# Will this change to a Trainium2 kernel pass its check?

The kernel runs 3 model parts in a row (loftr, citri, dsdec) on the 8 cores of one Trainium2 chip. It is written with Tile and Bass and kept as a source tree under src/, which a build step joins into one file. The check builds it, runs it in the instruction-level simulator with the race detector on, and compares the outputs with a reference. The source before the change passes.

## The change

~~~diff
--- a/src/citri/down.py
+++ b/src/citri/down.py
@@ -3,7 +3,7 @@
 from src.citri.plan import WDOWN
 from src.common import stream
 from src.common.gemm import block, product
-from src.common.ops import AF, OP, spread
+from src.common.ops import AF, OP
 W, BANK = 14, 5
 def begin(k, n):
     a = k.a
@@ -24,6 +24,7 @@
         if o == 0:
             stream.wait(nc.tensor, k, WDOWN)
             nc.tensor.wait_ge(k.small.bdown, 16)
+            nc.tensor.wait_ge(k.act, act)
             for i in range(8):
                 nc.tensor.matmul(out[i], a.brow[:, i // 4, i % 4 * 128:i % 4 * 128 + 128], a.pat[:], start=i == 0, stop=False, skip_group_check=True)
         elif o > 1:
@@ -43,15 +44,6 @@
         nc.scalar.wait_ge(k.pe, n.pe + i + 1)
         nc.scalar.activation(out=a.psend[:, o, :], in_=out, func=AF.Identity, bias=a.vc2[:, at:at + 1]).then_inc(k.act, 1)
     return n._replace(pe=n.pe + len(blocks), act=n.act + len(blocks))
-def rest(k, n):
-    pool, a = k.nc.gpsimd, k.a
-    pool.wait_ge(k.dve, n.dve)
-    pool.wait_ge(k.pair.parts, HALF)
-    pool.tensor_tensor(a.yT[:], a.precv[:], spread(a.gl[:, 2, :], 2, 128), OP.mult).then_inc(k.pool, 1)
-    pool.wait_ge(k.pool, n.pool + 1)
-    z = a.yT[:].rearrange("p (h b) t -> p h b t", h=2)
-    pool.tensor_tensor(z, z, spread(a.y0o[:], 1, 2), OP.add).then_inc(k.pool, 1)
-    return n._replace(pool=n.pool + 2)
 def own(k, n, blocks):
     for o in blocks:
         ins = product(k, k.a.f32(6 + o // 4)[:, o % 4 * 128:o % 4 * 128 + 128], ((block(k.a.wdown, i, o), k.a.hid2[:, i, 0, 0:128]) for i in range(8)))
@@ -59,11 +51,20 @@
             ins.then_inc(k.pe, 1)
             n = n._replace(pe=n.pe + 1)
     return n
-def gated(k, n, pe, pool):
+def scaled(k, n, pe):
+    for o in range(8):
+        k.nc.scalar.wait_ge(k.pe, pe - 1 + o // 4)
+        k.nc.scalar.mul(k.a.yT[:, o, :], k.a.f32(6 + o // 4)[:, o % 4 * 128:o % 4 * 128 + 128], k.a.gl[:, 2, o:o + 1]).then_inc(k.act, 1)
+    return n._replace(act=n.act + 8)
+def gated(k, n, act):
     nc, a = k.nc, k.a
-    nc.vector.wait_ge(k.pool, pool)
+    nc.vector.wait_ge(k.pair.parts, HALF)
     for o in range(8):
-        nc.vector.wait_ge(k.pe, pe - 1 + o // 4)
-        nc.vector.scalar_tensor_tensor(a.y1T[:, o, :], a.f32(6 + o // 4)[:, o % 4 * 128:o % 4 * 128 + 128], a.gl[:, 2, o:o + 1], a.yT[:, o, :], OP.mult, OP.add).then_inc(k.dve, 1)
-    return n._replace(dve=n.dve + 8)
+        nc.vector.scalar_tensor_tensor(a.y1T[:, o, :], a.precv[:, o, :], a.gl[:, 2, o:o + 1], a.y0o[:, o % 4, :], OP.mult, OP.add).then_inc(k.dve, 1)
+    nc.vector.wait_ge(k.act, act)
+    for h in range(2):
+        s = slice(4 * h, 4 * h + 4)
+        nc.vector.wait_ge(k.dve, n.dve + 4 * h + 4)
+        nc.vector.tensor_tensor(a.y1T[:, s, :], a.y1T[:, s, :], a.yT[:, s, :], OP.add).then_inc(k.dve, 1)
+    return n._replace(dve=n.dve + 10)
 
--- a/src/citri/load.py
+++ b/src/citri/load.py
@@ -10,6 +10,7 @@
 def taps(k, n):
     k.nc.tensor.wait_ge(k.small.taps, 16)
     k.nc.tensor.wait_ge(k.act, n.act)
+    k.nc.tensor.wait_ge(k.dve, n.dve)
     return consts.turn(k, n, k.a.vr2, 88, 7, k.a.vc2[:, 0:88])
 def columns(k, n):
     k.nc.tensor.wait_ge(k.small.citri, 112)
--- a/src/citri/out.py
+++ b/src/citri/out.py
@@ -1,7 +1,7 @@
 def turn(k, n, dve, mark):
     nc, a = k.nc, k.a
     for b in range(8):
-        nc.tensor.wait_ge(k.dve, dve - 7 + b)
+        nc.tensor.wait_ge(k.dve, dve - 1 + b // 4)
         ins = nc.tensor.transpose(a.bf(6)[:, b * 128:b * 128 + 128], a.y1T[:, b, :], a.ident[:])
     ins.then_inc(k.pe, 1)
     nc.scalar.wait_ge(k.pe, n.pe + 1)
--- a/src/citri/plan.py
+++ b/src/citri/plan.py
@@ -1,8 +1,8 @@
-WUP, WDOWN, WSQ, WEX = 4, 6, 7, 8
+WUP, WDOWN, WSQ, WEX = 11, 13, 14, 15
 DENSE = (
-    "ones10 vc2 diag wup wdown wsq wex vr3 vc3 csb cs turn ub mu2 c2 c2q rs3 gb2 hid2 pat wq3 qs qpad whose "
+    "ones10 vc2 diag wup wdown wsq wex vr3 vc3 csb cs turn ub mu2 c2 c2q rs3 gb2 hid2 pat wq3 rot lat2 lat3 lat4 lat5 latT2 qs qpad whose "
 )
 PAIR = (
-    "ident brow pat y0o gb2 h3p psend vc2 wup wdown wsq ysb wgate wupg wuk wukT wkv lat0 lat1 lat2 lat3 lat4 lat5 rot latT0 latT1 "
+    "ident brow pat y0o gb2 h3p psend vc2 wdown wsq ysb wuk wukT wkv lat3 lat4 lat5 latT3 latT4 latT5 "
 )
 
--- a/src/common/arena.py
+++ b/src/common/arena.py
@@ -47,18 +47,18 @@
 ]
 W1 = [("wk", [128, 4, 512], BF), ("wv", [128, 4, 512], BF), ("wq", [128, 4, 512], BF), ("wo", [128, 4, 512], BF)]
 W1B = [("wdown", [128, 8, 1024], BF)]
+W1C = [("wupg", [128, 16, 384], BF)]
 W2 = [("wmup", [128, 4, 1024], BF), ("wmdown", [128, 8, 512], BF)]
 W2B = [("wgate", [128, 16, 384], BF), ("hidall", [128, 8, 144], BF), ("fall", [128, 8, 96], BF)]
 W3 = [("wup", [128, 8, 1024], BF)]
 W3B = [(f"wuv{b}", [128, 2048], BF) for b in range(4)]
-W4 = [("wupg", [128, 16, 384], BF)]
+W4 = [(f"latT{b}", [128, 4, 512], BF) for b in range(3)]
 DIAG = [("diag", [128, 8, 11, 128], BF)]
-DIAGB = [(f"latT{b}", [128, 4, 512], BF) for b in range(6)]
-OWN = [("wq3", [128, 16, 384], BF), ("wsq", [128, 8, 128], BF), ("wex", [128, 1024], BF), *((f"lat{b}", [128, 4, 512], BF) for b in range(6)),
+DIAGB = [("wq3", [128, 16, 384], BF), ("wo3", [128, 16, 256], BF)]
+DIAGC = [("wdown3", [128, 24, 256], BF)]
+OWN = [*((f"latT{b}", [128, 4, 512], BF) for b in range(3, 6)), ("wsq", [128, 8, 128], BF), ("wex", [128, 1024], BF), *((f"lat{b}", [128, 4, 512], BF) for b in range(6)),
        ("rot", [128, 6, 4, 64], BF),
        ("wkv", [128, 16, 72], BF), ("wuk", [128, 4, 2, 128], BF), ("wukT", [128, 2, 512], BF)]
-LATE = [("wdown3", [128, 24, 256], BF)]
-LATE2 = [("wo3", [128, 16, 256], BF)]
 def plan():
     spots, marks = {}, {}
     def put(mark, base, items, room=None):
@@ -75,15 +75,16 @@
     put("act3b", c, ACT3B, 12832)
     e = put("w1", d, W1)
     put("w1b", d, W1B, e - d)
+    put("w1c", d, W1C, e - d)
     f = put("w2", e, W2)
     put("w2b", e, W2B, f - e)
     h = put("w3", f, W3)
     put("w3b", f, W3B, h - f)
     f = put("w4", h, W4)
-    g = max(put("diag", f, DIAG), put("diagb", f, DIAGB))
+    g = put("diag", f, DIAG)
+    put("diagb", f, DIAGB, g - f)
+    put("diagc", f, DIAGC, 12288)
     put("own", g, OWN)
-    put("late", g, LATE, 12288)
-    put("late2", spots["rot"][0], LATE2, 9472)
     return spots, marks
 class Arena:
     def __init__(self, nc):
--- a/src/common/exchange.py
+++ b/src/common/exchange.py
@@ -1,7 +1,9 @@
 from src.common.cores import CHIP_ARMS, engines, target
 EVERY = [list(range(8))]
-def broadcast(tc, *moves):
+def broadcast(tc, *moves, before=None):
     with tc.collective(replica_groups=EVERY, shared_outs=[dst for dst, _, _ in moves], sems=len(moves)) as cc:
+        if before:
+            before()
         incs = [cc.remote_dma_broadcast_einops(dst, src, remote_sem=recv, **pattern) for (dst, src, pattern), recv in zip(moves, cc.sems)]
         for (dst, _, _), recv, inc in zip(moves, cc.sems, incs):
             cc.wait_inc(recv, inc, acquire=[dst])
--- a/src/dsdec/cache.py
+++ b/src/dsdec/cache.py
@@ -13,7 +13,7 @@
         for h in range(2):
             k.nc.tensor.wait_ge(*((k.dve, dve) if h else (k.act, act)))
             if h == 0:
-                stream.wait(k.nc.tensor, k, LAT + first + i)
+                stream.wait(k.nc.tensor, k, LAT[first + i])
             cols = [slice(128 * (2 * h + c), 128 * (2 * h + c) + 128) for c in range(2)]
             transposes.turn(k, pair[h], ((k.a.lat[first + i][:, j, cols[c]], c * 512 + j * 128) for c in range(2) for j in range(4))).then_inc(k.pe, 1)
     return n._replace(pe=n.pe + 2 * len(banks))
--- a/src/dsdec/load.py
+++ b/src/dsdec/load.py
@@ -4,18 +4,17 @@
     return tile[:, :, 0:352], k.ins["dsdec_w_" + name].rearrange("(b p) c -> p b c", p=128), ()
 def values(k, b):
     return k.a.wuv[b][:], k.ins["dsdec_w_uv"].rearrange("(b p) h e -> p b (h e)", p=128)[:, b], ()
-def second(k):
-    a, ins = k.a, k.ins
-    return [(a.wq3[:], ins["dsdec_w_q"].rearrange("(b p) c -> p b c", p=128), ()), (a.wuk[:], ins["dsdec_w_uk"].rearrange("(b p) h e -> p b h e", p=128), ()),
-            *(cache(k, b) for b in range(2))]
-def rest(k):
-    return [*(cache(k, b) for b in range(2, 6)), (k.a.rot[:], k.ins["dsdec_rot_past"].rearrange("b (p j) c -> p b j c", p=128), ())]
+def keys(k):
+    return k.a.wuk[:], k.ins["dsdec_w_uk"].rearrange("(b p) h e -> p b h e", p=128), ()
+def second(k, conv):
+    return [(k.a.wq3[:], k.ins["dsdec_w_q"].rearrange("(b p) c -> p b c", p=128), ((k.pe, conv),)),
+            (k.a.rot[:], k.ins["dsdec_rot_past"].rearrange("b (p j) c -> p b j c", p=128), ())]
 def latent(k):
     k.nc.sync.dma_start(out=k.a.wkv[:], in_=k.ins["dsdec_w_kv"].rearrange("(b p) c -> p b c", p=128)).then_inc(k.small.latent, 16)
 def third(k):
-    return [columns_of(k, k.a.wgate, "gate"), columns_of(k, k.a.wupg, "up")]
+    return [*(values(k, b) for b in range(4)), columns_of(k, k.a.wgate, "gate")]
 def fourth(k):
-    return [*(values(k, b) for b in range(4)), (k.a.wo3[:], k.ins["dsdec_w_o"].rearrange("(b p) c -> p b c", p=128), ())]
+    return [(k.a.wo3[:], k.ins["dsdec_w_o"].rearrange("(b p) c -> p b c", p=128), ()), columns_of(k, k.a.wupg, "up")]
 def sixth(k):
     w = k.ins["dsdec_w_down"].rearrange("(r i) c -> i r c", r=8)
     t = k.a.wdown3[:].rearrange("p (r o) c -> p r o c", o=3)
--- a/src/dsdec/plan.py
+++ b/src/dsdec/plan.py
@@ -1,11 +1,10 @@
-WQ, WUK, LAT, ROT, WGATE, WUP, WUV, WO, WDOWN = 9, 10, 11, 17, 18, 19, 20, 24, 25
+LAT, WUK, WQ, ROT, WUV, WGATE, WO, WUP, WDOWN = (1, 2, 3, 5, 6, 7), 8, 16, 17, 18, 22, 23, 24, 25
 GATE = (
-    "ident eps e2r sq sqb vc2 gl wex x3f x3 x3q xg vc3 r3 r3c ones10 wq3 wkv qn qr turn wukT rot rotT lat2 lat3 lat4 lat5 latT2 latT3 latT4 latT5 wgate wupg "
-    "wdown hid2 precv yT y0o y1T "
+    "ident eps e2r sq sqb vc2 gl wex x3f x3 x3q xg vc3 r3 r3c ones10 wq3 wkv qn qr turn wukT rot rotT wuv0 wuv1 wuv2 wuv3 wgate wdown hid2 precv yT y0o y1T "
 )
 ATTEND = (
     "ones5 ident eps qall qpad kvall latn lsq gc krt turn latT0 latT1 latT2 latT3 latT4 latT5 rotT newT P smx dg PT whose pn PTn lat0 lat1 lat2 lat3 lat4 lat5 ctxT wuv0 wuv1 wuv2 "
-    "wuv3 wo3 fall "
+    "wuv3 wo3 wupg fall "
 )
 PROJECT = (
     "ones5 wo3 mixall "
--- a/src/dsdec/query.py
+++ b/src/dsdec/query.py
@@ -57,7 +57,7 @@
     nc.vector.wait_ge(k.pe, n.pe + 2)
     nc.vector.tensor_copy(qs[0:64, 8:10], a.f32(0)[0:64, 0:96].rearrange("p (i s b) -> p i s b", i=2, s=8)).then_inc(mark, 1)
     return n._replace(pe=n.pe + 2)
-def scatter(k):
+def scatter(k, before):
     exchange.broadcast(k.tc, (k.a.kvall[:], k.a.kvs[:], dict(rearrange="R (S b) c -> S b R c")),
-                       (k.a.qall[:].rearrange("p r i b -> p r (i b)"), k.a.qs[:].rearrange("p s i b -> p (s i b)"), dict(rearrange="R p (S f) -> S p R f")))
+                       (k.a.qall[:].rearrange("p r i b -> p r (i b)"), k.a.qs[:].rearrange("p s i b -> p (s i b)"), dict(rearrange="R p (S f) -> S p R f")), before=before)
 
--- a/src/dsdec/vectors.py
+++ b/src/dsdec/vectors.py
@@ -35,8 +35,7 @@
         for i in range(3):
             k.nc.vector.memset(a.whose[32 * i:32 * i + 32, t, 3 * t + i:3 * t + i + 1], 1.0).then_inc(k.dve, 1)
     return n._replace(dve=n.dve + 7, pool=n.pool + 2)
-def pads(k, n):
-    for t in (k.a.wgate, k.a.wupg):
-        k.nc.gpsimd.memset(t[:, :, 352:384], 0.0).then_inc(k.pool, 1)
-    return n._replace(pool=n.pool + 2)
+def pad(k, n, w):
+    k.nc.gpsimd.memset(w[:, :, 352:384], 0.0).then_inc(k.pool, 1)
+    return n._replace(pool=n.pool + 1)
 
--- a/src/loftr/load.py
+++ b/src/loftr/load.py
@@ -1,6 +1,7 @@
 import concourse.bass as bass
 from src.citri import load as citri
 from src.common import consts, stream
+from src.dsdec import load as cache
 from src.dsdec import vectors as dsdec
 from src.loftr.plan import WQ
 def weights(k, *names):
@@ -28,7 +29,7 @@
     bias(sp, k.small.loftr, 3, "b_o")
     consts.rows(sp, k.small.loftr, a.vr1b, [ins["loftr_" + v] for v in ("g_m", "b_m", "b_mup", "b_mdown")])
     sp.wait_ge(k.small.values, 32)
-    stream.run(k, WQ, weights(k, "w_q", "w_o"))
+    stream.run(k, WQ, [*weights(k, "w_q"), *(cache.cache(k, b) for b in range(2))])
     citri.vectors(k)
     dsdec.vectors(k)
 def columns(k, n):
--- a/src/loftr/plan.py
+++ b/src/loftr/plan.py
@@ -1,7 +1,7 @@
-WQ, WO, WMUP, WMDOWN = range(4)
+WQ, WO, WMUP, WMDOWN = 0, 4, 9, 10
 STATE = (
-    "ident ones5 ones10 ones11 e0 eps edge x vr1 vr1b brow vc1 xh st1 mv1 rs1 hT neg ek kk vv qT sn sd wk wv wq wo vr2 vr2b vc2 gl vr3 "
-    "gc csb "
+    "ident ones5 ones10 ones11 e0 eps edge x vr1 vr1b brow vc1 xh st1 mv1 rs1 hT neg ek kk vv qT sn sd wk wv wq vr2 vr2b vc2 gl vr3 "
+    "gc csb lat0 lat1 latT0 latT1 "
 )
 DENSE = (
     "ident e0 eps edge sall sn sd qT neg mixT x brow wo x1b ones5 mu1 c1 c1q rs2 h2 gb1 vc1 wmup hid1 wmdown y0c y0o "
--- a/src/schedule.py
+++ b/src/schedule.py
@@ -28,23 +28,28 @@
         n = kv.activate(k, n, p.pe)
         n = kv.state(k, n, k.mark.state)
         n = query.project(k, n)
+        n = cache.latents(k, n, 0, ((2, 3, 0), (6, 7, 0)))
         n = load2.taps(k, n)
         n = load2.columns(k, n)
         n = load.columns(k, n)
         n = consts.means(k, n)
         n = state.blank(k, n)
-        consts.warm(k, 3, 24)
         close(k, n, "state")
     return n
 def second(k, n):
     a = k.a
-    with section(k, "dense", "0123", plan1.DENSE + plan2.DENSE, ("h3", 1, "h3 wuk lat0 lat1", "4567"), ("y0r", 3, "y0r")):
+    with section(k, "dense", "0123", plan1.DENSE + plan2.DENSE, ("h3", 1, "h3 wuk", "4567"), ("y0r", 3, "y0r")):
         stream.behind(k, 1)
         n = vectors.columns(k, n)
         n = mlp.bias(k, n)
         n = norm2.bias(k, n)
         n = conv.diagonals(k, n, range(8))
         n = down.begin(k, n)
+        stream.run(k, plan3.LAT[2], [load3.cache(k, 2)])
+        stream.run(k, plan1.WO, load.weights(k, "w_o"))
+        stream.run(k, plan3.LAT[3], [*(load3.cache(k, b) for b in range(3, 6)), load3.keys(k)])
+        n = cache.latents(k, n, 2, ((1, 6, 0),))
+        consts.warm(k, 5, 16)
         n = state.total(k, n)
         n = query.mix(k, n)
         n = o = oproj.run(k, n)
@@ -62,18 +67,17 @@
         k.nc.vector.wait_ge(k.dve, n.dve)
         k.nc.vector.nop().then_inc(k.mark.h3, 1)
         n = u = up.run(k, n, True)
-        stream.run(k, plan3.WQ, load3.second(k))
+        stream.run(k, plan3.WQ, load3.second(k, c))
         close(k, n, "dense")
     k.tc.no_sync_barrier()
     return n, [u.act - 3 + b for b in range(4)]
 def half(k, n, free):
-    with section(k, "pair", "0123", plan2.PAIR, ("gate", 3, "e2s hid2", "4567")):
+    with section(k, "pair", "0123", plan2.PAIR, ("gate", 3, "e2s hid2 wup wgate", "4567")):
         stream.behind(k, 2)
         load3.latent(k)
-        stream.run(k, plan3.LAT + 2, load3.rest(k))
-        n = vectors.pads(k, n)
+        n = vectors.pad(k, n, k.a.wgate)
         n = cache.keys(k, n, 4)
-        n = cache.latents(k, n, 0, ((6, 7, 0), (6, 7, 1)))
+        n = cache.latents(k, n, 3, ((6, 7, 0), (5, 4, 0), (6, 7, 1)))
         before = n.act
         n = up.run(k, n, False, free, down.rows(k, n, before))
         n = n._replace(pe=n.pe + 1)
@@ -88,32 +92,28 @@
     a = k.a
     with section(k, "gate", "01234567", plan3.GATE, ("kvs", 1, "kvs"), ("qs", 2, "qs"), ("y1r", 1, "y1r")):
         stream.behind(k, 3)
-        stream.run(k, plan3.WGATE, load3.third(k))
+        stream.run(k, plan3.WUV, load3.third(k))
         n = down.own(k, n, range(6))
         n = gate.excite(k, n)
-        pool = down.rest(k, n).pool
         n = w = down.own(k, n, range(6, 8))
         n = gate.forward(k, n)
         n = f = query3.norm(k, n)
-        n = q = query3.project(k, n, f, k.mark.kvs)
+        n = h = down.scaled(k, n, w.pe)
+        n = query3.project(k, n, f, k.mark.kvs)
         n = query3.absorb(k, n, k.mark.qs)
         k.nc.tensor.wait_ge(k.mark.qs, 2)
-        n = g = down.gated(k, n._replace(pool=pool), w.pe, pool)
-        n = r = cache.rotary(k, n, (1, 2, 3))
-        n = s = cache.latents(k, n, 2, ((4, 5, 0),))
-        spots = ((0, 1, 0, r.dve - 1), (2, 3, r.act, r.dve))
-        before = n.pe
-        n = cache.copied(k, cache.turned(k, n, 3, spots), 3, spots, before)
-        n = cache.latents(k, n, 5, ((4, 5, 0),))
+        n = g = down.gated(k, n, h.act)
+        n = cache.rotary(k, n, (1, 2, 3))
         n = out2.turn(k, n, g.dve, k.mark.y1r)
         close(k, n, "gate")
     return n
 def fourth(k, n):
     with section(k, "attend", "0123456", plan3.ATTEND, ("mixs", 1, "mixs")):
         stream.behind(k, 4)
-        stream.run(k, plan3.WUV, load3.fourth(k))
+        stream.run(k, plan3.WO, load3.fourth(k))
         n = p = scores.pack(k, n)
         n = final.blank(k, n)
+        n = vectors.pad(k, n, k.a.wupg)
         k.nc.tensor.wait_ge(k.act, p.act)
         k.nc.tensor.wait_ge(k.dve, p.dve)
         n = u = scores.past(k, n, 0, range(5))
@@ -153,8 +153,9 @@
     gate.gather(k)
     stream.release(k)
     pair.parts(k, n)
-    n = third(k, n)
-    query3.scatter(k)
+    got = []
+    query3.scatter(k, lambda: got.append(third(k, n)))
+    (n,) = got
     stream.release(k)
     with solo(k, "rows1", k.y1[:, :], a.y1r[:]):
         rows.send(k, out2.places(k, k.y1), k.far.y1, k.sent.y1)
~~~

## Review

The change moves weights in the arena, reorders the weight stream, moves cache transposes and splits the gated step. This look opens the schedule: what do the state, dense and pair sections run before the change, and where do the stream.run calls stand in them?

~~~text
$ cat -n src/schedule.py | sed -n '1,80p'
1	from src.citri import conv, down, gate, pair, up
2	from src.citri import load as load2
3	from src.citri import norm as norm2
4	from src.citri import out as out2
5	from src.citri import plan as plan2
6	from src.common import consts, rows, stream
7	from src.common.kernel import START
8	from src.common.sections import close, section, solo
9	from src.dsdec import cache, context, final, latent, scores, vectors, weights
10	from src.dsdec import down as down3
11	from src.dsdec import load as load3
12	from src.dsdec import mlp as mlp3
13	from src.dsdec import oproj as oproj3
14	from src.dsdec import plan as plan3
15	from src.dsdec import query as query3
16	from src.loftr import kv, load, mlp, norm, oproj, out, query, state
17	from src.loftr import plan as plan1
18	def first(k):
19	    with section(k, "state", "01234567", plan1.STATE, ("state", 4, "ssend")):
20	        load.start(k)
21	        n = consts.fixed(k, START)
22	        k.nc.tensor.wait_ge(k.dve, 1)
23	        consts.warm(k, 3, 60)
24	        n, ready = norm.run(k, n)
25	        n = p = kv.project(k, n, ready)
26	        consts.warm(k, 5, 12)
27	        n = kv.counts(k, n)
28	        n = kv.activate(k, n, p.pe)
29	        n = kv.state(k, n, k.mark.state)
30	        n = query.project(k, n)
31	        n = load2.taps(k, n)
32	        n = load2.columns(k, n)
33	        n = load.columns(k, n)
34	        n = consts.means(k, n)
35	        n = state.blank(k, n)
36	        consts.warm(k, 3, 24)
37	        close(k, n, "state")
38	    return n
39	def second(k, n):
40	    a = k.a
41	    with section(k, "dense", "0123", plan1.DENSE + plan2.DENSE, ("h3", 1, "h3 wuk lat0 lat1", "4567"), ("y0r", 3, "y0r")):
42	        stream.behind(k, 1)
43	        n = vectors.columns(k, n)
44	        n = mlp.bias(k, n)
45	        n = norm2.bias(k, n)
46	        n = conv.diagonals(k, n, range(8))
47	        n = down.begin(k, n)
48	        n = state.total(k, n)
49	        n = query.mix(k, n)
50	        n = o = oproj.run(k, n)
51	        n = mlp.norm(k, n)
52	        n = mlp.up(k, n)
53	        n = vectors.turn(k, n)
54	        n = mlp.down(k, n)
55	        stream.run(k, plan1.WMUP, load.weights(k, "w_mup", "w_mdown"))
56	        stream.run(k, plan2.WUP, load2.second(k, o.pe))
57	        n, ready = conv.edges(k, n)
58	        n = conv.run(k, n, ready, lambda n: out.copy(k, out.turn(k, n), n.pe + 1, k.mark.y0r))
59	        c = n.pe
60	        n = vectors.blank(k, n)
61	        n = norm2.run(k, n, c)
62	        k.nc.vector.wait_ge(k.dve, n.dve)
63	        k.nc.vector.nop().then_inc(k.mark.h3, 1)
64	        n = u = up.run(k, n, True)
65	        stream.run(k, plan3.WQ, load3.second(k))
66	        close(k, n, "dense")
67	    k.tc.no_sync_barrier()
68	    return n, [u.act - 3 + b for b in range(4)]
69	def half(k, n, free):
70	    with section(k, "pair", "0123", plan2.PAIR, ("gate", 3, "e2s hid2", "4567")):
71	        stream.behind(k, 2)
72	        load3.latent(k)
73	        stream.run(k, plan3.LAT + 2, load3.rest(k))
74	        n = vectors.pads(k, n)
75	        n = cache.keys(k, n, 4)
76	        n = cache.latents(k, n, 0, ((6, 7, 0), (6, 7, 1)))
77	        before = n.act
78	        n = up.run(k, n, False, free, down.rows(k, n, before))
79	        n = n._replace(pe=n.pe + 1)
80	        n = gate.sums(k, n, k.mark.gate)
~~~

Lines 18 to 80 show the bodies of the state and dense sections, the first part of the pair section and the stream.run calls at lines 55, 56, 65 and 73; the diff shows another in src/loftr/load.py. Hazards to settle: wuv over wup, wq3 over diag, ring counts, lost waits. The stream calls are reordered by the change. This look opens the stream module: which queue carries the loads, which semaphore does wait use for an index, and what does run wait for?

~~~text
$ cat -n src/common/stream.py | sed -n '1,80p'
1	from src.common.kernel import RING
2	def run(k, first, loads):
3	    sp = k.nc.sync
4	    for i, (out, src, credits) in enumerate(loads, first):
5	        if i >= RING:
6	            sp.wait_ge(k.ring[i % RING], 16 * (i // RING))
7	        for sem, value in credits:
8	            sp.wait_ge(sem, value)
9	        sp.dma_start(out=out, in_=src).then_inc(k.ring[i % RING], 16)
10	def landed(k, i):
11	    return k.ring[i % RING], 16 * (i // RING + 1)
12	def wait(engine, k, i):
13	    engine.wait_ge(*landed(k, i))
14	def release(k):
15	    k.tc.no_sync_barrier()
16	    k.nc.gpsimd.nop().then_inc(k.go, 1)
17	    k.tc.no_sync_barrier()
18	def behind(k, i):
19	    k.nc.sync.wait_ge(k.go, i)
~~~

The stream module gives ring slot i modulo RING and wait value 16 times (i // RING + 1). This look opens the kernel module: what is RING?

~~~text
$ cat -n src/common/kernel.py | sed -n '1,80p'
1	from collections import namedtuple
2	from types import SimpleNamespace
3	from src.common.arena import Arena
4	from src.common.ops import BF
5	Counts = namedtuple("Counts", "pe act dve pool")
6	START = Counts(0, 0, 0, 0)
7	RING = 8
8	SMALL = "gains taps citri dsdec edge x0 x1 loftr keys values issued latent bdown"
9	SECTIONS = "state dense pair gate attend project mlp final"
10	MARKS = "state gate kvs qs mixs os hid3 pair y0 rows0 y0r y1r h3 parts rows1 y1 out0 out1 out2 out3"
11	ROWS = "y0 y1 fs"
12	class Kernel:
13	    def __init__(self, tc, ins, outs):
14	        def sems(kind, names, **options):
15	            return SimpleNamespace(**{n: tc.alloc_semaphore(f"{kind}_{n}", **options) for n in names.split()})
16	        self.tc, self.nc, self.ins, self.outs = tc, tc.nc, ins, outs
17	        self.a = Arena(tc.nc)
18	        self.pe, self.act, self.dve, self.pool = (tc.alloc_semaphore(f"at_{n}") for n in Counts._fields)
19	        self.ring = [tc.alloc_semaphore(f"ring{i}") for i in range(RING)]
20	        self.go = tc.alloc_semaphore("go")
21	        self.small, self.fin, self.mark = sems("small", SMALL), sems("fin", SECTIONS), sems("mark", MARKS)
22	        self.far, self.sent, self.own = sems("far", ROWS, fresh=True), sems("sent", ROWS + " pair"), sems("own", "y0 y1")
23	        self.pair = sems("pair", "credit h3 parts", fresh=True)
24	        self.y0 = tc.nc.dram_tensor("y0_every", [1280, 512], BF)
25	        self.y1 = tc.nc.dram_tensor("y1_every", [1024, 1024], BF)
~~~

RING is 8, read at kernel.py line 7. The cache module is touched by the change at its stream.wait index and its latents move into the state, dense and pair sections. This look asks what latents, keys, rotary, turned and copied wait for on each engine.

~~~text
$ cat -n src/dsdec/cache.py | sed -n '1,70p'
1	from src.common import stream
2	from src.dsdec.plan import LAT, ROT, WUK
3	from src.common import transposes
4	def keys(k, n, bank):
5	    nc, a = k.nc, k.a
6	    stream.wait(nc.tensor, k, WUK)
7	    transposes.turn(k, bank, ((a.wuk[:, c, h, :], h * 512 + c * 128) for h in range(2) for c in range(4))).then_inc(k.pe, 1)
8	    nc.vector.wait_ge(k.pe, n.pe + 1)
9	    nc.vector.tensor_copy(a.wukT[:].rearrange("p h c -> p (h c)"), a.bf(bank)).then_inc(k.dve, 1)
10	    return n._replace(pe=n.pe + 1, dve=n.dve + 1)
11	def turned(k, n, first, banks):
12	    for i, (*pair, act, dve) in enumerate(banks):
13	        for h in range(2):
14	            k.nc.tensor.wait_ge(*((k.dve, dve) if h else (k.act, act)))
15	            if h == 0:
16	                stream.wait(k.nc.tensor, k, LAT + first + i)
17	            cols = [slice(128 * (2 * h + c), 128 * (2 * h + c) + 128) for c in range(2)]
18	            transposes.turn(k, pair[h], ((k.a.lat[first + i][:, j, cols[c]], c * 512 + j * 128) for c in range(2) for j in range(4))).then_inc(k.pe, 1)
19	    return n._replace(pe=n.pe + 2 * len(banks))
20	def copied(k, n, first, banks, pe):
21	    nc = k.nc
22	    for i, (*pair, _, _) in enumerate(banks):
23	        for h, (engine, copy, sem) in enumerate(((nc.scalar, nc.scalar.copy, k.act), (nc.vector, nc.vector.tensor_copy, k.dve))):
24	            engine.wait_ge(k.pe, pe + 2 * i + h + 1)
25	            copy(k.a.latT[first + i][:, 2 * h:2 * h + 2, :].rearrange("p c s -> p (c s)"), k.a.bf(pair[h])).then_inc(sem, 1)
26	    return n._replace(act=n.act + len(banks), dve=n.dve + len(banks))
27	def latents(k, n, first, banks):
28	    banks = [(x, y, n.act + left, n.dve + left) for x, y, left in banks]
29	    return copied(k, turned(k, n, first, banks), first, banks, n.pe)
30	def rotary(k, n, banks):
31	    nc, a = k.nc, k.a
32	    stream.wait(nc.tensor, k, ROT)
33	    for i in range(3):
34	        bank = a.bf(banks[i])
35	        transposes.turn(k, banks[i], ((a.rot[:, 2 * i + b, j, :], b * 512 + j * 128) for b in range(2) for j in range(4))).then_inc(k.pe, 1)
36	        engine, copy, sem = ((nc.scalar, nc.scalar.copy, k.act) if i == 1 else (nc.vector, nc.vector.tensor_copy, k.dve))
37	        engine.wait_ge(k.pe, n.pe + i + 1)
38	        copy(a.rotT[:, 2 * i:2 * i + 2, :].rearrange("p b s -> p (b s)"), bank[0:64, :]).then_inc(sem, 1)
39	    return n._replace(pe=n.pe + 3, act=n.act + 1, dve=n.dve + 2)
~~~

The citri down module has the bank writes and the gated step. This look asks what begin, rows, partial and own read and wait for before the change.

~~~text
$ cat -n src/citri/down.py | sed -n '1,70p'
1	from src.citri.config import NEXT, SUM, VEC
2	from src.citri.pair import HALF
3	from src.citri.plan import WDOWN
4	from src.common import stream
5	from src.common.gemm import block, product
6	from src.common.ops import AF, OP, spread
7	W, BANK = 14, 5
8	def begin(k, n):
9	    a = k.a
10	    k.nc.gpsimd.memset(a.pat[:, 0:6], 1.0).then_inc(k.pool, 1)
11	    k.nc.gpsimd.memset(a.pat[:, 6:7], 128.0).then_inc(k.pool, 1)
12	    k.nc.gpsimd.memset(a.pat[:, 7:14], 0.0).then_inc(k.pool, 1)
13	    k.nc.sync.dma_start(out=a.brow[0:1, 0:2, :].rearrange("o i c -> o (i c)"), in_=k.ins["citri_b_down0"].rearrange("(o c) -> o c", o=1)).then_inc(k.small.bdown, 16)
14	    return n._replace(pool=n.pool + 3)
15	def rows(k, n, act):
16	    nc, a = k.nc, k.a
17	    out = [a.f32(BANK)[:, o * W:o * W + W] for o in range(8)]
18	    def piece(i):
19	        nc.tensor.wait_ge(k.act, act + i + 1)
20	        for o in range(8):
21	            ins = nc.tensor.matmul(out[o], block(a.wdown, i, o), a.hid2[:, i, :, NEXT.start:SUM + 1:2], start=False, stop=i == 7, skip_group_check=True)
22	        return ins
23	    def between(o):
24	        if o == 0:
25	            stream.wait(nc.tensor, k, WDOWN)
26	            nc.tensor.wait_ge(k.small.bdown, 16)
27	            for i in range(8):
28	                nc.tensor.matmul(out[i], a.brow[:, i // 4, i % 4 * 128:i % 4 * 128 + 128], a.pat[:], start=i == 0, stop=False, skip_group_check=True)
29	        elif o > 1:
30	            piece(o - 2)
31	        if o == 7:
32	            piece(6)
33	            piece(7).then_inc(k.pe, 1)
34	    return between
35	def partial(k, n, blocks, act):
36	    nc, a = k.nc, k.a
37	    for i, o in enumerate(blocks):
38	        out = a.f32(o % 4)[:, 0:128]
39	        if o >= 4:
40	            nc.tensor.wait_ge(k.act, act + o - 3)
41	        product(k, out, ((block(a.wdown, i, o), a.hid2[:, i, 1, 0:128]) for i in range(8))).then_inc(k.pe, 1)
42	        at = VEC["b_down"] + o
43	        nc.scalar.wait_ge(k.pe, n.pe + i + 1)
44	        nc.scalar.activation(out=a.psend[:, o, :], in_=out, func=AF.Identity, bias=a.vc2[:, at:at + 1]).then_inc(k.act, 1)
45	    return n._replace(pe=n.pe + len(blocks), act=n.act + len(blocks))
46	def rest(k, n):
47	    pool, a = k.nc.gpsimd, k.a
48	    pool.wait_ge(k.dve, n.dve)
49	    pool.wait_ge(k.pair.parts, HALF)
50	    pool.tensor_tensor(a.yT[:], a.precv[:], spread(a.gl[:, 2, :], 2, 128), OP.mult).then_inc(k.pool, 1)
51	    pool.wait_ge(k.pool, n.pool + 1)
52	    z = a.yT[:].rearrange("p (h b) t -> p h b t", h=2)
53	    pool.tensor_tensor(z, z, spread(a.y0o[:], 1, 2), OP.add).then_inc(k.pool, 1)
54	    return n._replace(pool=n.pool + 2)
55	def own(k, n, blocks):
56	    for o in blocks:
57	        ins = product(k, k.a.f32(6 + o // 4)[:, o % 4 * 128:o % 4 * 128 + 128], ((block(k.a.wdown, i, o), k.a.hid2[:, i, 0, 0:128]) for i in range(8)))
58	        if o % 4 == 3:
59	            ins.then_inc(k.pe, 1)
60	            n = n._replace(pe=n.pe + 1)
61	    return n
62	def gated(k, n, pe, pool):
63	    nc, a = k.nc, k.a
64	    nc.vector.wait_ge(k.pool, pool)
65	    for o in range(8):
66	        nc.vector.wait_ge(k.pe, pe - 1 + o // 4)
67	        nc.vector.scalar_tensor_tensor(a.y1T[:, o, :], a.f32(6 + o // 4)[:, o % 4 * 128:o % 4 * 128 + 128], a.gl[:, 2, o:o + 1], a.yT[:, o, :], OP.mult, OP.add).then_inc(k.dve, 1)
68	    return n._replace(dve=n.dve + 8)
~~~

down.scaled would read gl[:, 2] on scalar after its own wait on k.pe, where the old pool waited for k.dve at down.py line 48. This look asks which engine writes gl, and what waits stand in excite, forward, sums and squeeze.

~~~text
$ cat -n src/citri/gate.py | sed -n '1,70p'
1	from src.citri.config import NEXT, VEC
2	from src.citri.down import BANK, W
3	from src.citri.plan import WEX, WSQ
4	from src.common import exchange, stream
5	from src.common.ops import AF, AX, OP, spread
6	from src.common.gemm import product
7	ROWS, X, SQ = slice(0, 96), slice(96, 120), 120
8	def sums(k, n, mark):
9	    nc, a = k.nc, k.a
10	    y = a.f32(BANK)[:, 0:8 * W].rearrange("p (b j c) -> p b j c", b=8, j=2)
11	    nc.gpsimd.wait_ge(k.pool, n.pool)
12	    nc.gpsimd.tensor_copy(a.e2s[:, X].rearrange("p (b c) -> p b c", b=4), a.y0o[:, :, NEXT]).then_inc(mark, 1)
13	    nc.vector.wait_ge(k.pe, n.pe)
14	    with nc.allow_low_precision(reason="sums of all positions as operands of PE"):
15	        nc.vector.tensor_reduce(a.ysb[:], y[:, :, :, 6], AX.X, OP.add).then_inc(k.dve, 1)
16	    nc.vector.tensor_copy(a.e2s[:, ROWS].rearrange("p (b j c) -> p b j c", b=8, j=2), y[:, :, :, 0:6]).then_inc(mark, 1)
17	    return n._replace(dve=n.dve + 1)
18	def squeeze(k, n, mark):
19	    nc, a = k.nc, k.a
20	    stream.wait(nc.tensor, k, WSQ)
21	    nc.tensor.wait_ge(k.dve, n.dve)
22	    out = a.f32(4)[:, 0:1]
23	    product(k, out, ((a.wsq[:, i, :], a.ysb[:, i:i + 1]) for i in range(8))).then_inc(k.pe, 1)
24	    nc.vector.wait_ge(k.pe, n.pe + 1)
25	    nc.vector.tensor_copy(a.e2s[:, SQ:SQ + 1], out).then_inc(mark, 1)
26	    return n._replace(pe=n.pe + 1)
27	def gather(k):
28	    exchange.broadcast(k.tc, (k.a.e2r[:], k.a.e2s[:], exchange.GATHER))
29	def excite(k, n):
30	    nc, a = k.nc, k.a
31	    nc.vector.tensor_reduce(a.sq[:, 0:1], a.e2r[:, :, SQ], AX.X, OP.add).then_inc(k.dve, 1)
32	    nc.scalar.wait_ge(k.dve, n.dve + 1)
33	    nc.scalar.activation(out=a.sqb[:], in_=a.sq[:, 0:1], func=AF.Relu, scale=1 / 1024, bias=a.vc2[:, VEC["b_sq"]:VEC["b_sq"] + 1]).then_inc(k.act, 1)
34	    parts = a.e2r[:, :, ROWS].rearrange("p (q h) (b j c) -> p h j b q c", h=2, b=8, j=2)
35	    for h in range(2):
36	        out = a.x3f[:].rearrange("p b (q h c) -> p h b q c", q=4, h=2)[:, h]
37	        nc.vector.tensor_tensor(out, parts[:, h, 0], parts[:, 1 - h, 1], OP.add).then_inc(k.dve, 1)
38	    stream.wait(nc.tensor, k, WEX)
39	    nc.tensor.wait_ge(k.act, n.act + 1)
40	    for o in range(8):
41	        ins = nc.tensor.matmul(a.f32(4)[:, o:o + 1], a.wex[:, o * 128:o * 128 + 128], a.sqb[:], start=True, stop=True)
42	    ins.then_inc(k.pe, 1)
43	    nc.vector.wait_ge(k.pe, n.pe + 1)
44	    nc.vector.tensor_tensor(a.gl[:, 1, :], a.f32(4)[:, 0:8], a.vc2[:, VEC["b_ex"]:VEC["b_ex"] + 8], OP.add).then_inc(k.dve, 1)
45	    nc.scalar.wait_ge(k.dve, n.dve + 4)
46	    nc.scalar.activation(out=a.gl[:, 1, :], in_=a.gl[:, 1, :], func=AF.Tanh, scale=0.5).then_inc(k.act, 1)
47	    nc.scalar.preload_act_table_set("natural_log_exp_and_others")
48	    nc.vector.wait_ge(k.act, n.act + 2)
49	    nc.vector.scalar_tensor_tensor(a.gl[:, 2, :], a.gl[:, 1, :], 1.0, a.gl[:, 0, :], OP.add, OP.mult).then_inc(k.dve, 1)
50	    return n._replace(pe=n.pe + 1, act=n.act + 2, dve=n.dve + 5)
51	def forward(k, n):
52	    nc, a = k.nc, k.a
53	    x = a.e2r[:, :, X].rearrange("p r (b c) -> p b r c", b=4)
54	    t = a.x3f[:].rearrange("p b (r c) -> p b r c", r=8)
55	    out = a.x3[:].rearrange("p b (r c) -> p b r c", r=8)
56	    nc.vector.wait_ge(k.dve, n.dve)
57	    nc.vector.tensor_tensor(a.x3f[:], a.x3f[:], spread(a.gl[:, 2, :], 2, 48), OP.mult).then_inc(k.dve, 1)
58	    nc.vector.wait_ge(k.dve, n.dve + 1)
59	    for h in range(2):
60	        nc.vector.tensor_tensor(out[:, 4 * h:4 * h + 4], t[:, 4 * h:4 * h + 4], x, OP.add).then_inc(k.dve, 1)
61	    return n._replace(dve=n.dve + 3)
~~~

down.scaled will stand on scalar between query3.norm and query3.project. This look asks which waits scalar and vector meet in norm, project and absorb, which banks they take, and how scatter is formed.

~~~text
$ cat -n src/dsdec/query.py | sed -n '1,64p'
1	from src.common import exchange, stream
2	from src.common.ops import AF, OP, spread
3	from src.dsdec.config import VEC
4	from src.dsdec.plan import WQ
5	from src.common.gemm import product
6	def norm(k, n):
7	    nc, a = k.nc, k.a
8	    nc.scalar.wait_ge(k.dve, n.dve)
9	    nc.scalar.activation(out=a.x3q[:], in_=a.x3[:], func=AF.Square).then_inc(k.act, 1)
10	    nc.vector.wait_ge(k.dve, n.dve)
11	    for i in range(2):
12	        g = a.vc3[:, VEC["g_a"] + 8 * i:VEC["g_a"] + 8 * i + 8]
13	        nc.vector.tensor_tensor(a.xg[:, 8 * i:8 * i + 8, :], a.x3[:], spread(g, 2, 48), OP.mult).then_inc(k.dve, 1)
14	    nc.tensor.wait_ge(k.act, n.act + 1)
15	    product(k, a.f32(5)[:, 0:48], ((a.ones10[:], a.x3q[:, b, :]) for b in range(8))).then_inc(k.pe, 1)
16	    product(k, a.f32(0)[0:48, 0:1], ((a.x3q[:, b, :], a.ones10[:, 0:1]) for b in range(8))).then_inc(k.pe, 1)
17	    for i, (out, src, m) in enumerate(((a.r3[:], a.f32(5)[:, 0:48], 128), (a.r3c[:], a.f32(0)[0:48, 0:1], 48))):
18	        nc.scalar.wait_ge(k.pe, n.pe + i + 1)
19	        nc.scalar.activation(out=out, in_=src, func=AF.Ln, bias=a.eps[:m, 1:2]).then_inc(k.act, 1)
20	        nc.scalar.wait_ge(k.act, n.act + 2 * i + 2)
21	        nc.scalar.activation(out=out, in_=out, func=AF.Exp, scale=-0.5).then_inc(k.act, 1)
22	    return n._replace(pe=n.pe + 2, act=n.act + 5, dve=n.dve + 2)
23	def project(k, n, factor, mark):
24	    nc, a = k.nc, k.a
25	    q, r, kv = a.f32(1)[:, 0:96], a.f32(2)[0:64, 0:96], a.f32(3)[0:48, 0:72]
26	    stream.wait(nc.tensor, k, WQ)
27	    for out, at, m in ((q, 0, 128), (r, 128, 64)):
28	        for h in range(2):
29	            c = slice(h * 192 + at, h * 192 + at + m)
30	            ready = [[(k.dve, factor.dve - 1 + i // 8)] if i % 8 == 0 else [] for i in range(16)]
31	            ins = product(k, out[:, h * 48:h * 48 + 48], ((a.wq3[:, i, c], a.xg[:, i, :], *ready[i]) for i in range(16)))
32	        ins.then_inc(k.pe, 1)
33	    nc.tensor.wait_ge(k.small.latent, 16)
34	    product(k, kv, ((a.xg[:, i, :], a.wkv[:, i, :]) for i in range(16))).then_inc(k.pe, 1)
35	    nc.vector.wait_ge(k.act, factor.act - 2)
36	    for i, (out, src, m) in enumerate(((a.qn, q, 128), (a.qr, r, 64))):
37	        nc.vector.wait_ge(k.pe, n.pe + i + 1)
38	        nc.vector.tensor_tensor(out[:], src.rearrange("p (h t) -> p h t", h=2), spread(a.r3[0:m, :], 1, 2), OP.mult).then_inc(k.dve, 1)
39	    nc.scalar.wait_ge(k.act, factor.act)
40	    nc.scalar.wait_ge(k.pe, n.pe + 3)
41	    nc.scalar.activation(out=a.kvs[:], in_=kv, func=AF.Copy, scale=a.r3c[:, 0:1]).then_inc(mark, 1)
42	    return n._replace(pe=n.pe + 3, dve=n.dve + 2)
43	def absorb(k, n, mark):
44	    nc, a = k.nc, k.a
45	    nc.tensor.wait_ge(k.act, n.act)
46	    nc.tensor.wait_ge(k.dve, n.dve - 1)
47	    for c in range(4):
48	        for h in range(2):
49	            at = (2 * c + h) * 48
50	            ins = nc.tensor.matmul(a.f32(5)[:, at:at + 48], a.wukT[:, h, c * 128:c * 128 + 128], a.qn[:, h, :], start=True, stop=True)
51	    ins.then_inc(k.pe, 1)
52	    nc.tensor.wait_ge(k.dve, n.dve)
53	    nc.tensor.matmul(a.f32(0)[0:64, 0:96], a.turn[:], a.qr[:].rearrange("p h t -> p (h t)"), start=True, stop=True).then_inc(k.pe, 1)
54	    nc.scalar.wait_ge(k.pe, n.pe + 1)
55	    qs = a.qs[:].rearrange("p s i b -> p i s b")
56	    nc.scalar.copy(qs[:, 0:8], a.f32(5)[:, 0:384].rearrange("p (i s b) -> p i s b", i=8, s=8)).then_inc(mark, 1)
57	    nc.vector.wait_ge(k.pe, n.pe + 2)
58	    nc.vector.tensor_copy(qs[0:64, 8:10], a.f32(0)[0:64, 0:96].rearrange("p (i s b) -> p i s b", i=2, s=8)).then_inc(mark, 1)
59	    return n._replace(pe=n.pe + 2)
60	def scatter(k):
61	    exchange.broadcast(k.tc, (k.a.kvall[:], k.a.kvs[:], dict(rearrange="R (S b) c -> S b R c")),
62	                       (k.a.qall[:].rearrange("p r i b -> p r (i b)"), k.a.qs[:].rearrange("p s i b -> p (s i b)"), dict(rearrange="R p (S f) -> S p R f")))
~~~

gl[:, 2] comes from vector at gate.py line 49, and query.py line 8 makes scalar wait for it before scaled. The latents need state banks 2, 3, 6 and 7 to be free at the count after query.project. This look asks which banks query.project and query.mix use and which engine reads them.

~~~text
$ grep -rnE . src/loftr/query.py
1:from src.common import stream
2:from src.common.ops import AF, OP
3:from src.loftr.config import NP, SMALL
4:from src.loftr.plan import WQ
5:from src.common.gemm import block, product
6:def project(k, n):
7:    nc, a = k.nc, k.a
8:    stream.wait(nc.tensor, k, WQ)
9:    nc.tensor.wait_ge(k.small.loftr, 96)
10:    for h in range(2):
11:        for b in (2 * h, 2 * h + 1):
12:            out = a.f32(4 + h)[:, (b % 2) * NP:(b % 2) * NP + NP]
13:            ins = product(k, out, [(block(a.brow, 2, b), a.e0[:])] + [(block(a.wq, i, b), a.hT[:, i, :]) for i in range(4)])
14:        ins.then_inc(k.pe, 1)
15:    for h in range(2):
16:        nc.vector.wait_ge(k.pe, n.pe + h + 1)
17:        nc.vector.tensor_scalar(a.neg[:, h, 0:2 * NP], a.f32(4 + h)[:, 0:2 * NP], 0.0, None, OP.min).then_inc(k.dve, 1)
18:    for h in range(2):
19:        ek = a.ek[:, h, 0:2 * NP]
20:        nc.scalar.wait_ge(k.dve, n.dve + h + 1)
21:        nc.scalar.activation(out=ek, in_=a.neg[:, h, 0:2 * NP], func=AF.Exp).then_inc(k.act, 1)
22:        nc.vector.wait_ge(k.act, n.act + h + 1)
23:        out = a.qT[:, 2 * h:2 * h + 2, :].rearrange("p b c -> p (b c)")
24:        nc.vector.scalar_tensor_tensor(out, a.f32(4 + h)[:, 0:2 * NP], 0.0, ek, OP.max, OP.add).then_inc(k.dve, 1)
25:    return n._replace(pe=n.pe + 2, act=n.act + 2, dve=n.dve + 4)
26:def mix(k, n):
27:    nc, a = k.nc, k.a
28:    for h in range(2):
29:        for i, (w, bank) in enumerate(((a.sd, 3), (a.sn, 1))):
30:            if h == 0:
31:                nc.tensor.wait_ge(k.act, n.act - 1 + i)
32:                nc.tensor.wait_ge(k.dve, n.dve - 1 + i)
33:            for g in (2 * h, 2 * h + 1):
34:                ins = nc.tensor.matmul(a.f32(bank + h)[:, (g % 2) * NP:(g % 2) * NP + NP], w[:, g, :], a.qT[:, g, :], start=True, stop=True)
35:            ins.then_inc(k.pe, 1)
36:        den = a.neg[:, h, 0:2 * NP]
37:        nc.scalar.wait_ge(k.pe, n.pe + 2 * h + 1)
38:        nc.scalar.activation(out=den, in_=a.f32(3 + h)[:, 0:2 * NP], func=AF.Ln, scale=SMALL, bias=a.eps[:, 2:3]).then_inc(k.act, 1)
39:        nc.scalar.wait_ge(k.act, n.act + 2 * h + 1)
40:        nc.scalar.activation(out=den, in_=den, func=AF.Exp, scale=-1.0, bias=a.eps[:, 3:4]).then_inc(k.act, 1)
(44 lines in all)
~~~

This look asks which banks src/loftr/kv.py uses, which engines read them and which counts those readers raise.

~~~text
$ grep -rnE 'f32\(|bf\(|bank|wait|then_inc|return|^def |nc\.gpsimd' src/loftr/kv.py
5:def project(k, n, ready):
7:    for i, (w, sem, banks) in enumerate(((a.wk, k.small.keys, KEYS), (a.wv, k.small.values, VALUES))):
9:            out = a.f32(banks[t])[:m, :]
11:                    [(a.hT[:, b, first:first + m], w[:, b, :], *[ready[t][b]] * (i == 0)) for b in range(4)]).then_inc(k.pe, 1)
12:    return n._replace(pe=n.pe + 4)
13:def counts(k, n):
14:    k.nc.vector.wait_ge(k.small.edge, 16)
16:        k.nc.vector.tensor_copy(k.a.vv[:m, t, :, 64:65], k.a.edge[:m, t:t + 1].unsqueeze(1).broadcast_to([m, 4, 1])).then_inc(k.dve, 1)
17:    return n._replace(dve=n.dve + 2)
18:def activate(k, n, pe):
20:    keys = [a.f32(KEYS[t])[:m, :] for t, (_, m) in enumerate(TILES)]
22:        nc.vector.wait_ge(k.pe, pe - 3 + t)
23:        nc.vector.tensor_scalar(a.neg[:m, t, :], keys[t], 0.0, None, OP.min).then_inc(k.dve, 1)
24:        nc.scalar.wait_ge(k.dve, n.dve + t + 1)
25:        nc.scalar.activation(out=a.ek[:m, t, :], in_=a.neg[:m, t, :], func=AF.Exp).then_inc(k.act, 1)
26:    nc.scalar.wait_ge(k.small.edge, 16)
28:        nc.vector.wait_ge(k.act, n.act + t + 1)
29:        nc.vector.scalar_tensor_tensor(a.kk[:m, t, :], keys[t], 0.0, a.ek[:m, t, :], OP.max, OP.add).then_inc(k.dve, 1)
30:        v = a.f32(VALUES[t])[:m, :].rearrange("p (g c) -> p g c", g=4)
32:        nc.scalar.wait_ge(k.pe, pe - 1 + t)
33:        nc.scalar.activation(out=a.vv[:m, t, :, 0:64], in_=v[:, :, 0:64], func=AF.Copy, scale=mask).then_inc(k.act, 1)
34:        nc.scalar.activation(out=a.vv[:m, t, :, 65:129], in_=v[:, :, 64:128], func=AF.Copy, scale=mask).then_inc(k.act, 1)
35:    return n._replace(act=n.act + 6, dve=n.dve + 4)
36:def state(k, n, mark):
38:    nc.tensor.wait_ge(k.dve, n.dve)
39:    nc.tensor.wait_ge(k.act, n.act)
42:            out = a.f32(h)[:, (g % 2) * 129:(g % 2) * 129 + 129]
44:        ins.then_inc(k.pe, 1)
45:        p = a.f32(h)[:, 0:258].rearrange("p (g c) -> p g c", g=2)
46:        nc.scalar.wait_ge(k.pe, n.pe + h + 1)
47:        nc.scalar.activation(out=a.ssend[0:64, 2 * h:2 * h + 2, :], in_=p[0:64, :, 0:65], func=AF.Copy).then_inc(mark, 1)
48:        nc.vector.wait_ge(k.pe, n.pe + h + 1)
49:        nc.vector.tensor_copy(a.ssend[64:128, 2 * h:2 * h + 2, :], p[64:128, :, 64:129]).then_inc(mark, 1)
50:    return n._replace(pe=n.pe + 2)
~~~

In loftr/kv.py the banks of line 42 are 0 and 1, and their readers raise mark (lines 47 and 49); query.py line 12 uses banks 4 and 5. The readers of the KEYS and VALUES banks raise k.dve and k.act, and PE waits for both counts at kv.py lines 38 and 39, so nothing in these two files still holds 2, 3, 6 or 7 at n. The new wq3 load overlays diag and waits for k.pe at count c. This look asks whether conv.run returns a pe count that covers each matmul that reads diag, and which banks it uses.

~~~text
$ cat -n src/citri/conv.py | sed -n '1,75p'
1	from src.citri.config import CONV_N, FIRST, ORDER, OWN_IN, OWN_OUT, TAPS
2	from src.common.ops import OP, spread
3	from src.common.gemm import product
4	BANKS = (0, 1, 7)
5	def diagonals(k, n, blocks):
6	    for b in blocks:
7	        taps = k.a.vc2[:, 0:88].rearrange("p (j b) -> p j b", b=8)[:, :, b]
8	        k.nc.gpsimd.affine_select(out=k.a.diag[:, b], in_=spread(taps, 2, 128), compare_op=OP.is_equal, fill=0.0, base=0,
9	                                  pattern=[[0, TAPS], [-1, 128]], channel_multiplier=1).then_inc(k.pool, 1)
10	    return n._replace(pool=n.pool + len(blocks))
11	def edges(k, n):
12	    nc, a = k.nc, k.a
13	    early, late = (128, 5, 2), (122, 6, 3)
14	    for engine, sem, h, (first, m, e) in ((nc.gpsimd, k.pool, 0, early), (nc.gpsimd, k.pool, 0, late), (nc.vector, k.dve, 1, early), (nc.gpsimd, k.pool, 1, late)):
15	        cols = a.y0c[:, 2 * h:2 * h + 2, first:first + m]
16	        engine.wait_ge(*((k.act, n.act) if h else (k.dve, n.dve)))
17	        engine.tensor_scalar(cols, cols, a.edge[:, e:e + 1], None, OP.mult).then_inc(sem, 1)
18	    at = 0
19	    for first, m in OWN_IN:
20	        nc.gpsimd.tensor_copy(a.y0o[:, :, at:at + m], a.y0c[:, :, first:first + m]).then_inc(k.pool, 1)
21	        at += m
22	    ready = (((k.pool, n.pool + 2),), ((k.pool, n.pool + 3), (k.dve, n.dve + 1)))
23	    return n._replace(dve=n.dve + 1, pool=n.pool + 5), ready
24	def run(k, n, ready, half):
25	    nc, a = k.nc, k.a
26	    for s, b in enumerate(ORDER):
27	        for sem, value in ready[s // 4] if s % 4 == 0 else ():
28	            nc.tensor.wait_ge(sem, value)
29	        out = a.f32(BANKS[s // 3])[:, (s % 3) * CONV_N:(s % 3 + 1) * CONV_N]
30	        ins = product(k, out, ((a.diag[:, b, j, :], a.y0c[:, b % 4, FIRST + j:FIRST + j + CONV_N]) for j in range(TAPS)))
31	        if s in (2, 5, 7):
32	            ins.then_inc(k.pe, 1)
33	            n = n._replace(pe=n.pe + 1)
34	        if s == 4:
35	            n = half(n)
36	    return n
37	def parts(a, i):
38	    out, at, m = [], 0, (3, 3, 2)[i]
39	    bank = a.f32(BANKS[i])[:, 0:m * CONV_N].rearrange("p (b c) -> p b c", b=m)
40	    for first, n in OWN_OUT:
41	        out.append((bank[:, :, first:first + n], slice(3 * i, 3 * i + m), slice(at, at + n), m))
42	        at += n
43	    return out
~~~

conv.py lines 31 to 33 raise pe at s 7, so count c covers each diag read. This look asks where lib speaks of collectives and sections within them, to learn whether the new nesting builds.

~~~text
$ grep -rnE 'class TileCollective|cannot open|may not be opened|inside tc\.collective|in a tc\.collective|collective\(\) (body|block)|inside a (tc\.)?collective' lib/concourse
(library or docs, not printed)
~~~

The grep pointed to tile.py line 603, TileCollectiveContext, so this look reads there: what may the body hold before its first send?

~~~text
$ cat -n lib/concourse/tile.py | sed -n '603,682p'
(library or docs, not printed)
~~~

The lines read bear on the memory, count and order hazards named above; the section within the collective body and the size of the allowed error stay open. The question left is what the check gives on the changed kernel.

## Verdict

1. The change moves cache transposes into state, dense and pair, renumbers the stream, overlays tiles, and replaces the Pool step by scaled and gated.
2. Ring: sync issues the loads in rising order from index 0, RING 8 (kernel.py 7), and stream.py 6 waits for each slot's earlier load.
3. wq3 over diag: the load waits for k.pe at c, after conv.py 31-33. wuv over wup: piece(7), sums and mark.gate precede go 3; wup is listed under that mark.
4. Banks: kv.py and query.py count the readers. taps now waits for k.dve too. query.py 31-32 waits past the bank 1 and 6 copies; the new k.act wait guards bank 5; squeeze's k.dve wait guards bank 4.
5. gl[:, 2] from vector (gate.py 49): scalar waits at query.py 8 before scaled. gated waits for parts at HALF and for the act count; turn waits for dve - 1 and dve, the two in-place additions.
6. Open: the section inside the collective body. The collective puts both its ready signal and its transfers on Pool's queue (tile.py 605-606), the lines read show no ban, and the gate section lists neither kvall nor qall. Rounding of yT is open too, since no tolerance was printed; it is likely small. The nesting weighs most and likely builds.

Forecast: passes.

## The check

~~~text
tile_stack_loftr_citri_dsdec.py: 49 modules, 1618 lines
Relative error of output 0 in the simulator: 2.717e-03
Relative error of output 1 in the simulator: 4.004e-03
Relative error of output 2 in the simulator: 4.575e-03
1 passed
~~~

## What the pass rests on

The check passed with errors of 2.717e-03, 4.004e-03 and 4.575e-03, so nesting and rounding did no harm. The new k.act wait in down.rows guards bank 5; this look asks whether up.run meets another wait on k.act before between(0) runs.

~~~text
$ cat -n src/citri/up.py | sed -n '1,50p'
1	from src.citri.config import ORDER, SUM, VEC
2	from src.citri.pair import HALF
3	from src.citri.plan import WUP
4	from src.common import stream
5	from src.common.gemm import block, product
6	from src.common.ops import AF, OP
7	def run(k, n, own, free=(), between=None):
8	    nc, a = k.nc, k.a
9	    x, j, width = (a.h3, 0, 129) if own else (a.h3p, 1, 128)
10	    if not own:
11	        nc.tensor.wait_ge(k.pair.h3, HALF)
12	    for o in range(8):
13	        out = a.f32(o % 4)
14	        if o >= 4 or not own:
15	            nc.tensor.wait_ge(k.act, n.act + o - 3 if o >= 4 else free[o])
16	        ready = [[(k.dve, n.dve - 7 + i), stream.landed(k, WUP + b // 4)] if own and o == 0 else [] for i, b in enumerate(ORDER)]
17	        product(k, out[:, 0:width], ((block(a.wup, b, o), x[:, i, 0:width], *ready[i]) for i, b in enumerate(ORDER))).then_inc(k.pe, 1)
18	        if own:
19	            at = VEC["b_up"] + o
20	            nc.vector.wait_ge(k.pe, n.pe + o + 1)
21	            nc.vector.tensor_tensor(a.gb2[:, o:o + 1], out[:, 128:129], a.vc2[:, at:at + 1], OP.add).then_inc(k.dve, 1)
22	            nc.scalar.wait_ge(k.dve, n.dve + o + 1)
23	        nc.scalar.wait_ge(k.pe, n.pe + o + 1)
24	        with nc.allow_low_precision(reason="sums of 128 positions as operands of PE"):
25	            nc.scalar.activation(out=a.hid2[:, o, j, 0:128], in_=out[:, 0:128], func=AF.Gelu_apprx_tanh, bias=a.gb2[:, o:o + 1],
26	                                 accum_out=a.hid2[:, o, j, SUM:SUM + 1]).then_inc(k.act, 1)
27	        if between:
28	            between(o)
29	    return n._replace(pe=n.pe + 8, act=n.act + 8, dve=n.dve + (8 if own else 0))
~~~

The latents of the pair section turn into bank 5 ahead of up.run. This look asks which lines of the changed schedule place them and the rows matmuls.

~~~text
$ cat -n src/schedule.py | sed -n '73,92p'
73	    return n, [u.act - 3 + b for b in range(4)]
74	def half(k, n, free):
75	    with section(k, "pair", "0123", plan2.PAIR, ("gate", 3, "e2s hid2 wup wgate", "4567")):
76	        stream.behind(k, 2)
77	        load3.latent(k)
78	        n = vectors.pad(k, n, k.a.wgate)
79	        n = cache.keys(k, n, 4)
80	        n = cache.latents(k, n, 3, ((6, 7, 0), (5, 4, 0), (6, 7, 1)))
81	        before = n.act
82	        n = up.run(k, n, False, free, down.rows(k, n, before))
83	        n = n._replace(pe=n.pe + 1)
84	        n = gate.sums(k, n, k.mark.gate)
85	        m, act = n, n.act
86	        n = down.partial(k, n, range(1), act)
87	        n = gate.squeeze(k, n, k.mark.gate)
88	        n = down.partial(k, n, range(1, 8), act)
89	        close(k, n, "pair")
90	    return n
91	def third(k, n):
92	    a = k.a
~~~

The wait on k.act stands in between(0) of down.py. This look asks for its exact text in the changed file and for what stands around it.

~~~text
$ cat -n src/citri/down.py | sed -n '15,36p'
15	def rows(k, n, act):
16	    nc, a = k.nc, k.a
17	    out = [a.f32(BANK)[:, o * W:o * W + W] for o in range(8)]
18	    def piece(i):
19	        nc.tensor.wait_ge(k.act, act + i + 1)
20	        for o in range(8):
21	            ins = nc.tensor.matmul(out[o], block(a.wdown, i, o), a.hid2[:, i, :, NEXT.start:SUM + 1:2], start=False, stop=i == 7, skip_group_check=True)
22	        return ins
23	    def between(o):
24	        if o == 0:
25	            stream.wait(nc.tensor, k, WDOWN)
26	            nc.tensor.wait_ge(k.small.bdown, 16)
27	            nc.tensor.wait_ge(k.act, act)
28	            for i in range(8):
29	                nc.tensor.matmul(out[i], a.brow[:, i // 4, i % 4 * 128:i % 4 * 128 + 128], a.pat[:], start=i == 0, stop=False, skip_group_check=True)
30	        elif o > 1:
31	            piece(o - 2)
32	        if o == 7:
33	            piece(6)
34	            piece(7).then_inc(k.pe, 1)
35	    return between
36	def partial(k, n, blocks, act):
~~~

down.py line 27 holds the wait, and schedule.py line 80 puts a latent transpose into bank 5 before up.run. In up.py PE meets line 15 with free counts that date from dense. The question is whether line 27 alone orders the scalar read of bank 5 before the rows matmuls.

In the pair section cache.latents transposes half of lat4 into bank 5, and scalar copies it to latT4 as the second of three act increments. down.rows then writes bank 5 with PE. Before that write PE has waited for the first act increment of these latents (third pair, left 1), for pair.h3 and for free[0], a count from dense. The wait at down.py line 27, at the count after all three copies, covers the second copy. Without it nothing read orders the scalar read of bank 5 before the first rows matmuls, so the race detector should report a data race.

~~~diff
--- a/src/citri/down.py
+++ b/src/citri/down.py
@@ -24,7 +24,6 @@
         if o == 0:
             stream.wait(nc.tensor, k, WDOWN)
             nc.tensor.wait_ge(k.small.bdown, 16)
-            nc.tensor.wait_ge(k.act, act)
             for i in range(8):
                 nc.tensor.matmul(out[i], a.brow[:, i // 4, i % 4 * 128:i % 4 * 128 + 128], a.pat[:], start=i == 0, stop=False, skip_group_check=True)
         elif o > 1:
~~~

A data race: the race detector should report RaceCondition on PSUM bank 5 between the PE matmul of down.rows (down.py, between(0)) and the scalar copy of cache.copied that reads bank 5.

~~~text
tile_stack_loftr_citri_dsdec.py: 49 modules, 1617 lines
E   concourse.bass_interp.WorkerRaceCondition: Worker process crashed during simulation: 2 (exit code 1), 3 (exit code 1)
E   Worker 2 raised bass_rust.PsumBankConflict: PSUM bank conflict (core 1): PE WRITE(bank5) and the earlier Activation READ(bank5) both use PSUM bank 5, partitions 0-31, and nothing orders them: the earlier instruction is Activation instruction #75 and engine PE is only synchronized with Activation instructions through #74. Two engines may not access one 2048-byte PSUM bank within the same 32-partition quadrant at the same time, reads included and whether or not their bytes overlap (here partitions 0-127 on Activation and 0-127 on PE): the bank is one single-ported RAM per partition and the hardware does not arbitrate. On trn2 the NEFF runs to completion and NRT reports TRAINIUM_NC_ERROR_TYPE_PSUM_COLLISION (NRT_EXEC_COMPLETED_WITH_ERR, code 1004), a colliding read can return corrupted data and a colliding Activation or DVE write is mostly dropped; measured for every pairing of a PE write, an Activation read or write and a DVE read or write in one block, clean across quadrants and across banks. Order the two with a semaphore wait, or put them on different banks. (neuron-cc's schedul
E   Prior Instruction I-2576 : ACT TensorCopy wait:S[at_pe]>=58 out=[dt.bfloat16@timed_kernel/latT4_230_set:[[2048, 128], [1, 1024]]] in=[dt.bfloat16@bank5_set:[[1024, 128], [1, 1024]]]  update:S[at_act]++1 layer=timed_kernel
E   Current Instruction I-2597 :  PE Matmult wait:S[small_bdown]>=16 out=[dt.float32@bank5_set:[[512, 128], [1, 14]]] in=[dt.bfloat16@timed_kernel/pat_181_set:[[14, 128], [1, 14]], dt.bfloat16@timed_kernel/brow_101_set:[[2048, 128], [1, 128]]] start_tensor_calc=True stop_tensor_calc=False tile_size=(128, 128) tile_position=(0, 0)  layer=timed_kernel
E   Prior READ AP: PhysicalAccessPattern(ap=[[1024, 128], [1, 1024]], offset=0, dtype=dt.bfloat16, dynamic_ap_info=None, memref='bank5', memsetref='bank5_set', shape_register=None, bass_ap=None)
E   Current WRITE AP: PhysicalAccessPattern(ap=[[512, 128], [1, 14]], offset=0, dtype=dt.float32, dynamic_ap_info=None, memref='bank5', memsetref='bank5_set', shape_register=None, bass_ap=None)
E   Prior Instruction Traceback:
E     File "test_sim_stack_loftr_citri_dsdec.py", line 1161, in test_tile_stack_loftr_citri_dsdec
E       _rtest()
E     File "test_sim_stack_loftr_citri_dsdec.py", line 867, in test_tile_stack_loftr_citri_dsdec
E       _ret = tile_stack_loftr_citri_dsdec_kernel(tc, ins, outs)
E     File "src/main.py:9, in tile_stack_loftr_citri_dsdec_kernel
E       schedule__run(common_kernel__Kernel(tc, ins, outs))
E     File "src/schedule.py:152, in schedule__run
E       n = schedule__half(k, n, free)
E     File "src/schedule.py:80, in schedule__half
E       n = dsdec_cache__latents(k, n, 3, ((6, 7, 0), (5, 4, 0), (6, 7, 1)))
E     File "src/dsdec/cache.py:29, in dsdec_cache__latents
E       return dsdec_cache__copied(k, dsdec_cache__turned(k, n, first, banks), first, banks, n.pe)
E     File "src/dsdec/cache.py:25, in dsdec_cache__copied
E       copy(k.a.latT[first + i][:, 2 * h:2 * h + 2, :].rearrange("p c s -> p (c s)"), k.a.bf(pair[h])).then_inc(sem, 1)
E   Current Instruction Traceback:
E     File "test_sim_stack_loftr_citri_dsdec.py", line 1161, in test_tile_stack_loftr_citri_dsdec
E       _rtest()
E     File "test_sim_stack_loftr_citri_dsdec.py", line 867, in test_tile_stack_loftr_citri_dsdec
E       _ret = tile_stack_loftr_citri_dsdec_kernel(tc, ins, outs)
E     File "src/main.py:9, in tile_stack_loftr_citri_dsdec_kernel
E       schedule__run(common_kernel__Kernel(tc, ins, outs))
E     File "src/schedule.py:152, in schedule__run
E       n = schedule__half(k, n, free)
E     File "src/schedule.py:82, in schedule__half
E       n = citri_up__run(k, n, False, free, citri_down__rows(k, n, before))
E     File "src/citri/up.py:28, in citri_up__run
E       between(o)
E     File "src/citri/down.py:28, in between
E       nc.tensor.matmul(out[i], a.brow[:, i // 4, i % 4 * 128:i % 4 * 128 + 128], a.pat[:], start=i == 0, stop=False, skip_group_check=True)
E   (The other workers' errors are in this exception's `raised`, and on stderr.)
1 failed
~~~

## Why

In the changed pair section, cache.latents transposes half of lat4 into PSUM bank 5, scalar copies it to latT4, and down.rows then writes bank 5 with PE. The new wait on k.act in src/citri/down.py, between(0), covers that copy. With this wait the check passed; without it worker 2 reported PE synchronized with Activation only through #74, while the copy was #75. The runs do not isolate the other overlays, the stream order or the split gated step.

The forecast of the try named the two accesses correctly but expected RaceCondition; worker 2 raised PsumBankConflict, inside WorkerRaceCondition.

In the pair section, reusing a bank that cache.latents had filled held where PE's wait reached the copy out of that bank, before and after the change, and failed where it reached only an earlier copy.

Read before the verdict: src/schedule.py:1-80, src/common/stream.py:1-80, src/common/kernel.py:1-80, src/dsdec/cache.py:1-70, src/citri/down.py:1-70, src/citri/gate.py:1-70, src/dsdec/query.py:1-64, src/citri/conv.py:1-75, lib/concourse/tile.py:603-682.
